# Will this change to a Trainium2 kernel pass its check?

The kernel runs 3 model parts in a row (pe, gru, lumina) on the 8 cores of one Trainium2 chip. It is written with Tile and Bass and kept as a source tree under src/, which a build step joins into one file. The check builds it, runs it in the instruction-level simulator with the race detector on, and compares the outputs with a reference. The source before the change passes.

## The change

~~~diff
--- a/src/lumina/layer.py
+++ b/src/lumina/layer.py
@@ -15,7 +15,7 @@
 def weigh_heads(k, turns, v, early):
     mixed = attention.run(k, turns, v, early.seed, early.make)
     early.keep()
-    output.partials(k, mixed)
+    return output.partials(k, mixed)
 def middle(k, x, idle):
     return output.finish(k, x, idle)
 
--- a/src/lumina/output.py
+++ b/src/lumina/output.py
@@ -24,6 +24,7 @@
         mark = k.pe.mark(product(m, 1))
         spreads.append(reduce.spread(k, m, banks_of(m), mark))
         reduce.send(k, "att", spreads, "nall")
+    return spreads[-2:]
 def finish(k, x_mark, idle):
     nc, sb = k.nc, k.sb
     idle()
--- a/src/lumina/plan.py
+++ b/src/lumina/plan.py
@@ -64,11 +64,9 @@
     ("l_y", V0 + 29696, (P, 12, 32), BF, "l_down", "end"),
     ("l_yn", V0 + 30464, (32, 1536), BF, "l_down", "end"),
 )
-AFTER_TRUNK = ("l_h2all", "l_x2", "l_x2b", "l_c", "l_sq2", "l_rstd", "l_h2", "l_hid", "l_sg", "l_c2", "l_y", "l_yn", "g_yT")
+AFTER_TRUNK = ("l_hid", "l_sg", "l_c2", "l_y", "l_yn")
 def trunk_use(rows):
     return [row[0] for row in rows if row[0] not in AFTER_TRUNK]
-HEADS_USE = ("k_mats", "k_minus", "pe_y0", "g_hT", "g_w_o", "g_b_o", "g_yT", "l_qa", "l_ka", "l_va", "l_m2", "l_PT", "l_lnr", "l_rl", "l_mix", "l_w_o", "l_send", "l_recv")
-MIDDLE_USE = ("k_mats", "k_eps", "g_yT", "g_y1", "l_mod", "l_g2", "l_recv", "l_x2", "l_xT", "l_x2b", "l_c", "l_sq2", "l_rstd", "l_h2", "l_h2all")
 TAIL_USE = (
     "k_mats", "l_mod", "l_recv", "l_x2", "l_h2all", "l_w_gate", "l_w_up", "l_w_down", "l_sg", "l_hid", "l_send", "l_c2", "l_y", "l_yn",
 )
--- a/src/schedule.py
+++ b/src/schedule.py
@@ -17,7 +17,7 @@
     sb = k.sb
     y0, y0_last, y1 = Rows(k, "y0", 160, 896), Rows(k, "y0_last", 160, 128), Rows(k, "y1", 96, 768)
     y2 = [Rows(k, "y2a", 32, 768), Rows(k, "y2b", 32, 768)]
-    with passage(k, "trunk", plan.trunk_use(sb.rows), (), (y0, y0_last, y1)):
+    with passage(k, "trunk", plan.trunk_use(sb.rows), (y0, y0_last, y1)):
         y, last_product, entry, angles = pe.run(k)
         angles.spread(k)
         ones, folded, y0_rows = enter.blank(k), fold.Fold(k), mlp.RowsOf(k, y, banks.of("rows0"))
@@ -46,13 +46,14 @@
         y0_last.send(k, 128, 32, sb.pe_y0n[0:32, 1, 896:1024], (k.act, marks[1]))
         early = gru.Early(k, g)
         k.pe.after(k.pool, blanks)
-        lumina.weigh_heads(k, turns, v, early)
-    def send_early():
-        mark = early.rows()
-        warm(k, banks.of("warm_wo2"), 7)
-        k.x.arrived(k.pool, "att1")
-        y1.send(k, 0, 64, sb.g_y1[0:64, 0], mark)
-    with passage(k, "middle", plan.MIDDLE_USE, (y0, y0_last, y1)):
+        free = lumina.weigh_heads(k, turns, v, early)
+        def send_early():
+            for line, mark in free:
+                k.pe.after(line, mark)
+            mark = early.rows()
+            warm(k, banks.of("warm_wo2"), 7)
+            k.x.arrived(k.pool, "att1")
+            y1.send(k, 0, 64, sb.g_y1[0:64, 0], mark)
         x2 = lumina.middle(k, x, send_early)
         for out in (y0, y0_last, y1):
             out.arrived(k, k.sp)
~~~

## Review

The change merges the middle passage of src/schedule.py into the trunk passage. How does src/schedule.py call passage, and what stood between the old passages?

~~~text
$ cat -n src/schedule.py | sed -n '1,80p'
1	from concourse import mybir
2	from src.common import banks, tables
3	from src.common.results import Rows
4	from src.common.sections import passage
5	from src.common.warm import warm
6	from src.gru import layer as gru
7	from src.gru.output import rows as rows_of
8	from src.lumina import enter, fold, plan, project
9	from src.lumina import layer as lumina
10	from src.lumina import mlp as mlp_of_lumina
11	from src.pe import layer as pe
12	from src.pe import mlp
13	def run(k):
14	    with k.tc.manual_schedule(engines={mybir.EngineType.SP}):
15	        stages(k)
16	def stages(k):
17	    sb = k.sb
18	    y0, y0_last, y1 = Rows(k, "y0", 160, 896), Rows(k, "y0_last", 160, 128), Rows(k, "y1", 96, 768)
19	    y2 = [Rows(k, "y2a", 32, 768), Rows(k, "y2b", 32, 768)]
20	    with passage(k, "trunk", plan.trunk_use(sb.rows), (), (y0, y0_last, y1)):
21	        y, last_product, entry, angles = pe.run(k)
22	        angles.spread(k)
23	        ones, folded, y0_rows = enter.blank(k), fold.Fold(k), mlp.RowsOf(k, y, banks.of("rows0"))
24	        g, late = gru.run(k, entry, lambda: lumina.prefetch_late(k), folded, angles.make)
25	        x, free = enter.norm_and_send(k, g, late, lambda: y0_rows.turn(range(3)))
26	        folded.scale()
27	        folded.weights()
28	        last = rows_of(k, sb.l_xT[:, 0:6], (k.dve, x), banks.of("rows1_late"), sb.g_y1[:, 1], k.act)
29	        y0_rows.turn(range(3, 7))
30	        wide, narrow = y0_rows.copy(slice(0, 896))
31	        for line, mark in free:
32	            k.pe.after(line, mark)
33	        project.seed(k, folded, (0,))
34	        k.pe.after(k.act, last)
35	        mlp.output_chunk(k, y, 7, *last_product())
36	        k.pe.after(k.act, narrow)
37	        project.seed(k, folded, (1,))
38	        blanks = enter.blank_rows(k)
39	        k.x.arrived(k.pool, "nall")
40	        y0.send(k, 0, 128, sb.pe_y0n[:, 0, 0:896], (k.act, wide))
41	        y0.send(k, 128, 32, sb.pe_y0n[0:32, 1, 0:896], (k.act, narrow))
42	        y1.send(k, 64, 32, sb.g_y1[0:32, 1], (k.act, last))
43	        marks = []
44	        turns, v = project.run(k, folded, angles.mark, ones, lambda: marks.extend(mlp.last_rows(k, y, banks.of("rows0_last"))))
45	        y0_last.send(k, 0, 128, sb.pe_y0n[:, 0, 896:1024], (k.act, marks[0]))
46	        y0_last.send(k, 128, 32, sb.pe_y0n[0:32, 1, 896:1024], (k.act, marks[1]))
47	        early = gru.Early(k, g)
48	        k.pe.after(k.pool, blanks)
49	        lumina.weigh_heads(k, turns, v, early)
50	    def send_early():
51	        mark = early.rows()
52	        warm(k, banks.of("warm_wo2"), 7)
53	        k.x.arrived(k.pool, "att1")
54	        y1.send(k, 0, 64, sb.g_y1[0:64, 0], mark)
55	    with passage(k, "middle", plan.MIDDLE_USE, (y0, y0_last, y1)):
56	        x2 = lumina.middle(k, x, send_early)
57	        for out in (y0, y0_last, y1):
58	            out.arrived(k, k.sp)
59	        k.x.arrived(k.sp, "h2b")
60	        warm(k, banks.of("warm_wo2"), 12)
61	        tables.use(k, tables.SILU)
62	    y0.store(k, k.outs[0], 10, slice(0, 896))
63	    y0_last.store(k, k.outs[0], 10, slice(896, 1024))
64	    y1.store(k, k.outs[1], 6)
65	    with passage(k, "tail", plan.TAIL_USE, y2[:1], y2[1:]):
66	        mlp_of_lumina.run(k, x2, lambda part, rows, ready: y2[part].send(k, 0, 32, rows, ready))
67	        k.x.departed(k.pool, k.x.sent)
68	        y2[0].arrived(k, k.sp)
69	    y2[0].store(k, k.outs[2], 2, slice(0, 768))
70	    with passage(k, "last", (), y2[1:]):
71	        y2[1].arrived(k, k.sp)
72	    y2[1].store(k, k.outs[2], 2, slice(768, 1536), (k.nc.sync, k.nc.scalar))
~~~

Lines 20 and 55 of src/schedule.py open two passages, trunk and middle, which become one; line 20 now drops its empty fourth argument. What does passage do at entry and exit, and what does each of its arguments mean?

~~~text
$ cat -n src/common/sections.py | sed -n '1,80p'
1	from contextlib import contextmanager
2	@contextmanager
3	def passage(k, name, uses, rows=(), sends=()):
4	    lines = (k.pe, k.act, k.dve, k.pool) if uses else ()
5	    done = {(r.got, 1): [r.buf[:, :, :]] for r in rows}
6	    if uses:
7	        fin = k.tc.alloc_semaphore(f"fin_{name}")
8	        done[fin, len(lines)] = [*k.sb.whole(uses), *(r.buf[:, :, :] for r in sends)]
9	    with k.tc.tile_critical(name=name, done=done):
10	        yield
11	        for line in lines:
12	            line.after(line, line.n)
13	            line.e.nop().then_inc(fin, 1)
~~~

Which rows, offsets and phases does src/lumina/plan.py give to the tiles that the change takes out of AFTER_TRUNK?

~~~text
$ cat -n src/lumina/plan.py | sed -n '1,80p'
1	from src.common.names import BF, F32, P
2	from src.pe.plan import A0, W_DN
3	W0 = 68608
4	V0 = 4096
5	L0, L1 = A0, A0 + 29184 + 18048
6	ROWS = (
7	    ("l_w_qkv", W0, (P, 12, 576), BF, "down", "l_qkv"),
8	    ("l_w_o", W0 + 13824, (P, 2, 1536), BF, "down", "l_wo"),
9	    ("l_w_mod", W_DN + 32768, (P, 12, 1152), BF, "att", "wo"),
10	    ("l_w_gate", W0 + 47616, (P, 12, 512), BF, "gru", "l_ff"),
11	    ("l_w_up", W0 + 59904, (P, 12, 512), BF, "gru", "l_ff"),
12	    ("l_w_down", W0 + 72192, (P, 4, 1536), BF, "gru", "l_down"),
13	    ("l_silu", 3264, (P, 12), BF, "start", "wo"),
14	    ("l_modown", 3296, (P, 9), F32, "start", "gru"),
15	    ("l_mod", 3360, (P, 8, 9), F32, "start", "end"),
16	    ("l_g1", 3648, (P, 12), F32, "start", "end"),
17	    ("l_g2", 3712, (P, 12), F32, "start", "end"),
18	    ("l_th", 3776, (P, 12), F32, "start", "gru"),
19	    ("l_c0", 3872, (P, 12), F32, "start", "gru"),
20	    ("l_nT", L0 + 25856, (P, 6, 32), BF, "l_in", "l_in"),
21	    ("l_cx", L0 + 26240, (P, 6, 32), F32, "l_in", "l_in"),
22	    ("l_sqx", L0 + 27008, (P, 6, 32), BF, "l_in", "l_in"),
23	    ("l_rx", L0 + 27392, (P, 2, 32), F32, "l_in", "l_in"),
24	    ("l_nall", L0 + 7680, (P, 8, 6, 32), BF, "up", "l_qkv"),
25	    ("l_sh", 3936, (P, 12), BF, "start", "end"),
26	    ("l_brow", W0 + 22272, (P, 576), BF, "gru", "l_qkv"),
27	    ("l_f0", L0 + 5120, (P, 576), F32, "gru", "l_in"),
28	    ("l_f1", L0 + 10752, (P, 576), F32, "gru", "l_in"),
29	    ("l_f2", L0 + 13056, (P, 576), F32, "gru", "l_in"),
30	    ("l_f3", L0 + 15360, (P, 576), F32, "gru", "l_in"),
31	    ("l_f4", L0 + 52480, (P, 576), F32, "gru", "l_in"),
32	    ("l_f5", W0 + 19968, (P, 576), F32, "gru", "l_in"),
33	    ("l_xT", L1, (P, 12, 32), BF, "l_in", "l_wo"),
34	    ("l_angx", W0 + 84480, (P, 8, 2, 32, 2), BF, "gru", "l_in"),
35	    ("l_angn", L0 + 7424, (P, 2, 2, 32), BF, "up", "l_in"),
36	    ("l_cosT", W0 + 86784, (P, 256), BF, "gru", "l_qkv"),
37	    ("l_sinT", W0 + 87296, (P, 256), BF, "gru", "l_qkv"),
38	    ("l_recv", V0, (P, 8, 384), BF, "l_in", "l_down"),
39	    ("l_h2all", V0 + 6144, (P, 8, 12, 32), BF, "l_in", "l_ff"),
40	    ("l_sq", V0 + 18432, (P, 3, 256), BF, "l_qkv", "l_qkv"),
41	    ("l_rs", V0 + 19968, (P, 3, 256), F32, "l_qkv", "l_qkv"),
42	    ("l_ln", V0 + 23040, (P, 3, 256), F32, "l_qkv", "l_qkv"),
43	    ("l_qg", V0 + 26112, (P, 3, 256), BF, "l_qkv", "l_qkv"),
44	    ("l_t1", V0 + 27648, (P, 3, 256), BF, "l_qkv", "l_qkv"),
45	    ("l_t2", V0 + 29184, (P, 3, 256), BF, "l_qkv", "l_qkv"),
46	    ("l_qa", W_DN + 19456, (P, 3, 256), BF, "gru", "l_att"),
47	    ("l_ka", W_DN + 20992, (P, 3, 256), BF, "gru", "l_att"),
48	    ("l_va", W_DN + 22528, (P, 2, 3, 128), BF, "gru", "l_att"),
49	    ("l_PT", V0 + 35328, (P, 3, 2, 256), BF, "l_att", "l_att"),
50	    ("l_lnr", V0 + 38400, (P, 2, 256), F32, "l_att", "l_att"),
51	    ("l_rl", V0 + 40448, (P, 2, 256), F32, "l_att", "l_att"),
52	    ("l_m2", V0 + 42496, (P, 6), BF, "l_att", "l_att"),
53	    ("l_mix", V0 + 42528, (P, 2, 256), BF, "l_in", "l_wo"),
54	    ("l_send", V0 + 43552, (P, 8, 12, 32), BF, "l_wo", "l_down"),
55	    ("l_x2", V0 + 18432, (P, 12, 32), F32, "l_wo", "l_down"),
56	    ("l_x2b", V0 + 19968, (P, 12, 32), BF, "l_wo", "l_wo"),
57	    ("l_c", V0 + 20736, (P, 12, 32), F32, "l_wo", "l_wo"),
58	    ("l_sq2", V0 + 22272, (P, 12, 32), BF, "l_wo", "l_wo"),
59	    ("l_rstd", V0 + 23040, (P, 2, 32), F32, "l_wo", "l_wo"),
60	    ("l_h2", V0 + 23296, (P, 12, 32), BF, "l_wo", "l_wo"),
61	    ("l_hid", V0 + 24064, (P, 4, 256), BF, "l_ff", "l_down"),
62	    ("l_sg", V0 + 26112, (P, 2, 256), F32, "l_ff", "l_ff"),
63	    ("l_c2", V0 + 28160, (P, 12, 32), F32, "l_down", "l_down"),
64	    ("l_y", V0 + 29696, (P, 12, 32), BF, "l_down", "end"),
65	    ("l_yn", V0 + 30464, (32, 1536), BF, "l_down", "end"),
66	)
67	AFTER_TRUNK = ("l_h2all", "l_x2", "l_x2b", "l_c", "l_sq2", "l_rstd", "l_h2", "l_hid", "l_sg", "l_c2", "l_y", "l_yn", "g_yT")
68	def trunk_use(rows):
69	    return [row[0] for row in rows if row[0] not in AFTER_TRUNK]
70	HEADS_USE = ("k_mats", "k_minus", "pe_y0", "g_hT", "g_w_o", "g_b_o", "g_yT", "l_qa", "l_ka", "l_va", "l_m2", "l_PT", "l_lnr", "l_rl", "l_mix", "l_w_o", "l_send", "l_recv")
71	MIDDLE_USE = ("k_mats", "k_eps", "g_yT", "g_y1", "l_mod", "l_g2", "l_recv", "l_x2", "l_xT", "l_x2b", "l_c", "l_sq2", "l_rstd", "l_h2", "l_h2all")
72	TAIL_USE = (
73	    "k_mats", "l_mod", "l_recv", "l_x2", "l_h2all", "l_w_gate", "l_w_up", "l_w_down", "l_sg", "l_hid", "l_send", "l_c2", "l_y", "l_yn",
74	)
~~~

src/schedule.py has weigh_heads at line 49 and middle at line 56. What does src/lumina/output.py do in partials and finish, and which banks and marks does spreads hold?

~~~text
$ cat -n src/lumina/output.py | sed -n '1,80p'
1	from src.common import banks, consts, norm
2	from src.common.names import P
3	from src.common.warm import warm
4	from src.lumina import mod, reduce
5	from src.lumina.config import EPS, GATE_A, KC, OWN, PARTS, SHIFT_M, TOKENS, WIDTH
6	BANKS, BANKS_SUM, BANKS_NORM, BANK_SPARE = (banks.of(n) for n in ("part", "sum", "l_norm", "warm_wo2"))
7	def partials(k, mixed):
8	    nc, sb = k.nc, k.sb
9	    spreads, banks_of = [], lambda m: sb.bank(BANKS[m % 4])[:, 0:TOKENS]
10	    for i in range(2):
11	        k.stream.wait(k.pe, f"l_w_o{i}")
12	    def product(m, chunk):
13	        if m >= 4 and chunk == 0:
14	            k.pe.after(*spreads[m - 4])
15	        for h in ((0, 1), (2,))[chunk]:
16	            k.pe.after(k.dve, mixed[h])
17	        w = sb.l_w_o[:, chunk, m * P : (m + 1) * P]
18	        return nc.tensor.matmul(banks_of(m), lhsT=w, rhs=sb.l_mix[:, chunk], start=chunk == 0, stop=chunk == 1)
19	    for m in range(4):
20	        product(m, 0)
21	    for m in range(KC):
22	        if m >= 4:
23	            product(m, 0)
24	        mark = k.pe.mark(product(m, 1))
25	        spreads.append(reduce.spread(k, m, banks_of(m), mark))
26	        reduce.send(k, "att", spreads, "nall")
27	def finish(k, x_mark, idle):
28	    nc, sb = k.nc, k.sb
29	    idle()
30	    k.dve.after(k.dve, x_mark)
31	    for part, chunks in enumerate(PARTS):
32	        x2 = sb.l_x2[:, chunks]
33	        reduce.gated(k, "att", part, BANKS_SUM[part], GATE_A, x2)
34	        k.dve.mark(nc.vector.tensor_add(sb.l_x2b[:, chunks], x2, sb.l_xT[:, chunks]))
35	        x2_mark = k.dve.mark(nc.vector.tensor_add(x2, x2, sb.l_xT[:, chunks]))
36	    def gather(part, mark):
37	        chunks = PARTS[part]
38	        k.pool.after(k.dve, mark)
39	        k.x.gather(f"h2{'ab'[part]}", sb.l_h2all[:, :, chunks].rearrange("p r c t -> p r (c t)"), sb.l_h2[:, chunks].rearrange("p c t -> p (c t)"), (k.pool, "att1"))
40	    steps = norm.short_norm(
41	        k, x2_mark, sb.l_x2[:, :, :], sb.l_x2b[:, :, :], (k.dve, x2_mark - 1), sb.l_c[:, :, :], sb.l_sq2[:, :, :], sb.l_rstd[:, 1], sb.l_rstd[:, 0], KC, OWN, WIDTH,
42	        consts.eps(k, EPS), BANKS_NORM, sb.l_h2[:, :, :], sb.l_g2[:, :], mod.vector(k, SHIFT_M, 0, KC), PARTS, gather,
43	    )
44	    for count in (4, 8):
45	        next(steps)
46	        warm(k, BANK_SPARE, count)
47	    norm.finish(steps)
48	    return x2_mark
~~~

When uses is not empty, passage ends with a nop on PE, ACT, DVE and Pool that raises fin; partials uses banks part and finish warms warm_wo2. Hazards named: PSUM of the last products overwritten by rows, warm, sums or norm; SBUF of l_x2 to l_h2 at V0+18432 onward; tiles outside a passage's done list; lost waits between engines. Which banks do the rows of src/common/banks.py give, and which overlaps are allowed?

~~~text
$ cat -n src/common/banks.py | sed -n '38,67p'
38	    ("l_v", (6, 7), "l_qkv", "l_qkv", ()),
39	    ("l_score", (0, 1, 2), "l_att", "l_att", ()),
40	    ("l_max", (3, 4, 5), "l_att", "l_att", ()),
41	    ("l_out", (3, 4, 5), "l_att", "l_att", ("l_max",)),
42	    ("l_row", (6, 7), "l_att", "l_att", ()),
43	    ("warm_att", (7,), "l_att", "l_att", ("l_row",)),
44	    ("early", (7,), "l_att", "l_att", ("l_row", "warm_att")),
45	    ("part", (0, 1, 2, 6), "l_wo", "l_wo", ()),
46	    ("sum", (7, 0), "l_wo", "l_wo", ("part",)),
47	    ("rows1_early", (2,), "l_wo", "l_wo", ("part",)),
48	    ("l_norm", (3, 4), "l_wo", "l_wo", ()),
49	    ("warm_wo2", (5,), "l_wo", "l_wo", ()),
50	    ("gate", (0, 2), "l_ff", "l_ff", ()),
51	    ("gated", (1, 6), "l_ff", "l_ff", ()),
52	    ("part2", (3, 4, 5, 7), "l_down", "l_down", ()),
53	    ("sum2", (0, 6), "l_down", "l_down", ()),
54	    ("rows2", (1, 2), "l_down", "l_down", ()),
55	)
56	def checked(rows):
57	    stage, table = STAGES.index, {}
58	    for i, (name, banks, first, last, _) in enumerate(rows):
59	        for other, others, a, b, _ in rows[:i]:
60	            meet = stage(first) <= stage(b) and stage(a) <= stage(last) and set(banks) & set(others)
61	            assert not meet or other in rows[i][4], (other, name)
62	        table[name] = banks
63	    return table
64	TABLE = checked(ROWS)
65	def of(name):
66	    banks = TABLE[name]
67	    return banks[0] if len(banks) == 1 else banks
~~~

Line 45 of src/common/banks.py gives part banks 0, 1, 2, 6; line 46 gives sum 7 and 0, line 47 gives rows1_early 2, line 48 gives l_norm 3 and 4, line 49 gives warm_wo2 5. Product m uses part entry m % 4, so bank 2 is m = 10 and bank 0 is m = 8 at the last turn. Which engine reads each product in spread, and who writes banks 7 and 0 in gated?

~~~text
$ cat -n src/lumina/reduce.py | sed -n '1,80p'
1	from src.common.names import P
2	from src.lumina import mod
3	from src.lumina.config import OWN, PARTS
4	def count(part):
5	    return PARTS[part].stop - PARTS[part].start
6	def spread(k, m, ps, mark):
7	    dst, src = k.sb.l_send[:, :, m], ps.rearrange("p (s t) -> p s t", t=OWN)
8	    line, copy = ((k.act, k.nc.scalar.copy), (k.dve, k.nc.vector.tensor_copy))[m % 2]
9	    line.after(k.pe, mark)
10	    k.x.departed(line, k.send_free)
11	    return line, line.mark(copy(dst, src))
12	def send(k, key, spreads, behind):
13	    for i, chunks in enumerate(PARTS):
14	        if len(spreads) == chunks.stop:
15	            for line, mark in spreads[-2:]:
16	                k.pool.after(line, mark)
17	            dst = k.sb.l_recv[:, :, :].rearrange("p r (m t) -> p r m t", t=OWN)[:, :, chunks].rearrange("p r m t -> p r (m t)")
18	            k.x.scatter(f"{key}{i}", dst, k.sb.l_send[:, :, chunks].rearrange("p s m t -> p s (m t)"), (k.pool, behind))
19	def total(k, key, part, bank):
20	    cols, n = slice(PARTS[part].start * OWN, PARTS[part].stop * OWN), count(part) * OWN
21	    ps = k.sb.bank(bank)[:, 0:n]
22	    k.x.arrived(k.pe, f"{key}{part}")
23	    for r in range(8):
24	        inst = k.nc.tensor.matmul(ps, lhsT=k.sb.k_ident[:, :], rhs=k.sb.l_recv[:, r, cols], start=(r == 0), stop=(r == 7))
25	    return ps.rearrange("p (m t) -> p m t", t=OWN), k.pe.mark(inst)
26	def gated(k, key, part, bank, which, out):
27	    sums, mark = total(k, key, part, bank)
28	    gate = mod.vector(k, which, PARTS[part].start, count(part)).unsqueeze(2).broadcast_to([P, count(part), OWN])
29	    k.dve.after(k.pe, mark)
30	    return k.dve.chain(k.nc.vector.tensor_mul(out, sums, gate))
~~~

Lines 8 and 11 of src/lumina/reduce.py answered: ACT copies even m and DVE odd m, so the two marks in spreads[-2:] are ACT for m = 10 and DVE for m = 11; PE writes banks 7 and 0 in total, after it waits for att arrivals. Where are the lines with after, mark and chain defined?

~~~text
$ grep -rnE 'def (after|mark|chain|arrived|departed|whole|scatter|gather|bank|wait|send|store)\b|^class |alloc_semaphore|tile_critical|passage\(' src
src/main.py:11:class Kern:
src/pe/first.py:12:class First:
src/pe/norm.py:5:class Norm:
src/pe/output.py:6:class Own:
src/pe/layer.py:10:class Loads:
src/pe/mlp.py:59:class RowsOf:
src/pe/project.py:5:class Fold:
src/pe/project.py:33:class Chunks:
src/pe/attention.py:11:class State:
src/gru/output.py:4:class Output:
src/gru/layer.py:16:class Entry:
src/gru/layer.py:35:class Early:
src/gru/steps.py:8:class Steps:
src/schedule.py:20:    with passage(k, "trunk", plan.trunk_use(sb.rows), (), (y0, y0_last, y1)):
src/schedule.py:55:    with passage(k, "middle", plan.MIDDLE_USE, (y0, y0_last, y1)):
src/schedule.py:65:    with passage(k, "tail", plan.TAIL_USE, y2[:1], y2[1:]):
src/schedule.py:70:    with passage(k, "last", (), y2[1:]):
src/common/arena.py:16:class Arena:
src/common/arena.py:28:    def whole(self, names):
src/common/arena.py:31:    def bank(self, first, count=1):
src/common/sections.py:3:def passage(k, name, uses, rows=(), sends=()):
src/common/sections.py:7:        fin = k.tc.alloc_semaphore(f"fin_{name}")
src/common/sections.py:9:    with k.tc.tile_critical(name=name, done=done):
src/common/lines.py:1:class Line:
src/common/lines.py:4:        self.sem = tc.alloc_semaphore(f"line_{name}")
src/common/lines.py:7:    def mark(self, inst):
src/common/lines.py:11:    def chain(self, inst):
src/common/lines.py:15:    def after(self, line, value):
src/common/lines.py:19:class Batch:
src/common/lines.py:21:        self.name, self.sem, self.n = name, tc.alloc_semaphore(f"batch_{name}"), 0
src/common/stream.py:2:class Stream:
src/common/stream.py:5:        self.sems = [tc.alloc_semaphore(f"stream_{i}") for i in range(LANES)]
src/common/stream.py:25:    def wait(self, line, key):
src/common/stream.py:29:    def arrived(self, line, i):
src/common/results.py:2:class Rows:
src/common/results.py:6:        self.got = k.tc.alloc_semaphore(f"got_{name}")
src/common/results.py:7:    def send(self, k, at, n, src, *ready):
src/common/results.py:13:    def arrived(self, k, line):
src/common/results.py:18:    def store(self, k, out, blocks, cols=slice(None), queues=()):
src/common/rope.py:2:class Tables:
(56 lines in all)
~~~

The grep placed the engine lines in src/common/lines.py. How do mark, chain and after count and order instructions?

~~~text
$ cat -n src/common/lines.py | sed -n '1,40p'
1	class Line:
2	    def __init__(self, tc, engine, name):
3	        self.e, self.name = engine, name
4	        self.sem = tc.alloc_semaphore(f"line_{name}")
5	        self.n = 0
6	        self.seen = {}
7	    def mark(self, inst):
8	        inst.then_inc(self.sem, 1)
9	        self.n += 1
10	        return self.n
11	    def chain(self, inst):
12	        value = self.mark(inst)
13	        self.after(self, value)
14	        return value
15	    def after(self, line, value):
16	        if value and self.seen.get(line.name, 0) < value:
17	            self.e.wait_ge(line.sem, value)
18	            self.seen[line.name] = value
19	class Batch:
20	    def __init__(self, tc, name):
21	        self.name, self.sem, self.n = name, tc.alloc_semaphore(f"batch_{name}"), 0
22	    def load(self, engine, out, in_):
23	        engine.dma_start(out=out, in_=in_).then_inc(self.sem, 16)
24	        self.n += 16
25	        return self
26	    def done(self, line):
27	        if line.seen.get(self.name, 0) < self.n:
28	            line.e.wait_ge(self.sem, self.n)
29	            line.seen[self.name] = self.n
~~~

Marks are monotonic per line (lines 7 to 10 of src/common/lines.py). The grep placed Early in src/gru/layer.py at line 35. What do make, keep and rows write, and on which engines?

~~~text
$ cat -n src/gru/layer.py | sed -n '1,80p'
1	from src.common import banks, tables
2	from src.common.lines import Batch
3	from src.common.warm import warm
4	from src.gru import load, output, state, steps
5	def prefetch(k, between):
6	    up = k.up_done
7	    for items, mark in ((load.input_weights(k), up[0]), (load.recurrent_weights(k), up[3]), (between, up[7]), (load.output_weights(k), up[7])):
8	        for key, out, in_ in items:
9	            k.stream.push(key, out, in_, [(k.pe, mark), (k.dve, k.x2_moved)])
10	def small_loads(k, free):
11	    batch = Batch(k.tc, "gru_small")
12	    for line, mark in free:
13	        k.pool.after(line, mark)
14	    load.small(k, batch)
15	    return batch
16	class Entry:
17	    def __init__(self, k, small):
18	        self.k, self.g, self.small, self.blank = k, steps.Steps(), small, state.blank(k)
19	    def chunk(self, c, mark):
20	        if c == 0:
21	            state.first(self.k, self.g, self.small, self.blank)
22	        self.last = mark
23	def run(k, entry, start, fold, angles):
24	    g, late = entry.g, output.Output(k, 2, 1, banks.of("late"))
25	    def seed():
26	        k.pe.after(k.act, fold.rows)
27	        warm(k, banks.of("warm_gru"), 2)
28	        late.seed()
29	    def beside(parts):
30	        return lambda: [part() for part in parts]
31	    fills = {3: (fold.scale, fold.scale), 4: (fold.scale, fold.scale), 5: (fold.scale, fold.keep_shift)}
32	    steps.run(k, g, entry.last, {0: start, 4: beside((angles, fold.shift)), 5: seed}, fills)
33	    tables.use(k, tables.ATTENTION)
34	    return g, late
35	class Early:
36	    def __init__(self, k, g):
37	        self.k, self.g, self.part = k, g, output.Output(k, 0, 2, (banks.of("early"),))
38	    def seed(self, i):
39	        self.part.seed((i,))
40	    def make(self):
41	        self.made = self.part.add(self.g, 0)
42	    def keep(self):
43	        k = self.k
44	        k.act.after(k.pe, self.made)
45	        self.kept = k.act.mark(k.nc.scalar.copy(k.sb.g_yT[:, :, :], self.part.banks[0]))
46	    def rows(self):
47	        k = self.k
48	        return k.act, output.rows(k, k.sb.g_yT[:, :, :], (k.act, self.kept), banks.of("rows1_early"), k.sb.g_y1[:, 0], k.act)
~~~

Early.keep reads bank 7 on ACT before the ACT copy of m = 10. src/lumina/output.py imports norm from src/common and calls short_norm at line 40. Which engines write l_c, l_sq2, l_rstd and l_h2 there, and behind which waits?

~~~text
$ cat -n src/common/norm.py | sed -n '1,80p'
1	from src.common.names import ACT, ALU, P
2	def affine(k, line, out, x, scale, shift):
3	    if line is k.act:
4	        return line.mark(k.nc.scalar.activation(out=out, in_=x, func=ACT.Identity, scale=scale, bias=shift))
5	    return line.mark(k.nc.vector.tensor_scalar(out=out, in0=x, scalar1=scale, scalar2=shift, op0=ALU.mult, op1=ALU.add))
6	def sums(k, parts, bank, n):
7	    ps = k.sb.bank(bank)[:, 0:n]
8	    for i, (part, line, mark) in enumerate(parts):
9	        k.pe.after(line, mark)
10	        inst = k.nc.tensor.matmul(ps, lhsT=k.sb.k_ones[:, :], rhs=part, start=(i == 0), stop=(i == len(parts) - 1))
11	    return k.pe.mark(inst)
12	def root(k, bank, n, mark, width, eps, ln, rstd):
13	    nc = k.nc
14	    k.act.after(k.pe, mark)
15	    m = k.act.mark(nc.scalar.activation(out=ln, in_=k.sb.bank(bank)[:, 0:n], func=ACT.Ln, scale=1.0 / width, bias=eps))
16	    k.act.after(k.act, m)
17	    m = k.act.mark(nc.scalar.activation(out=rstd, in_=ln, func=ACT.Exp, scale=-0.5))
18	    return m
19	def finish(steps):
20	    while True:
21	        try:
22	            next(steps)
23	        except StopIteration as end:
24	            return end.value
25	def feature_norm(k, x, x_mark, parts, c, sq, ln, rstd, chunks, n, width, eps, banks, out, gain, bias):
26	    nc, sb = k.nc, k.sb
27	    total = sums(k, parts, banks[0], n)
28	    mean = sb.bank(banks[0])[:, 0:n].unsqueeze(1).broadcast_to([P, chunks, n])
29	    k.dve.after(k.pe, total)
30	    k.dve.after(k.dve, x_mark)
31	    half, squares, centred = chunks // 2, [], {}
32	    for a, b in ((0, half), (half, chunks)):
33	        centred[a] = k.dve.mark(
34	            nc.vector.scalar_tensor_tensor(out=c[:, a:b], in0=mean[:, a:b], scalar=-1.0 / width, in1=x[:, a:b], op0=ALU.mult, op1=ALU.add)
35	        )
36	        k.act.after(k.dve, centred[a])
37	        m = k.act.mark(nc.scalar.activation(out=sq[:, a:b], in_=c[:, a:b], func=ACT.Square))
38	        squares += [(sq[:, i], k.act, m) for i in range(a, b)]
39	    yield
40	    total = sums(k, squares, banks[1], n)
41	    m = root(k, banks[1], n, total, width, eps, ln, rstd)
42	    yield
43	    k.dve.after(k.act, m)
44	    k.dve.after(k.dve, centred[half])
45	    scaled = [k.dve.mark(nc.vector.tensor_mul(c[:, a:b], c[:, a:b], rstd.unsqueeze(1).broadcast_to([P, half, n]))) for a, b in ((0, half), (half, chunks))]
46	    marks = []
47	    for line, rows in ((k.act, range(half + 1)), (k.dve, range(half + 1, chunks))):
48	        for i in rows:
49	            line.after(k.dve, scaled[i // half])
50	            last = affine(k, line, out[:, i], c[:, i], gain(i), bias(i))
51	        marks.append((line, last))
52	    return marks
53	def short_norm(k, x_mark, x, xb, ready, c, sq, ln, rstd, chunks, n, width, eps, banks, out, gain, bias, parts, follow):
54	    nc, sb = k.nc, k.sb
55	    wide = lambda column: column.unsqueeze(2).broadcast_to([P, column.shape[1], n])
56	    row = lambda ap, count=chunks: ap.unsqueeze(1).broadcast_to([P, count, n])
57	    total = sums(k, [(xb[:, i], *ready) for i in range(chunks)], banks[0], n)
58	    k.dve.after(k.pe, total)
59	    k.dve.after(k.dve, x_mark)
60	    centred = k.dve.chain(nc.vector.scalar_tensor_tensor(out=c, in0=row(sb.bank(banks[0])[:, 0:n]), scalar=-1.0 / width, in1=x, op0=ALU.mult, op1=ALU.add))
61	    k.act.after(k.dve, centred)
62	    squared = k.act.mark(nc.scalar.activation(out=sq, in_=c, func=ACT.Square))
63	    yield
64	    total = sums(k, [(sq[:, i], k.act, squared) for i in range(chunks)], banks[1], n)
65	    m = root(k, banks[1], n, total, width, eps, ln, rstd)
66	    k.dve.after(k.act, squared)
67	    gained = k.dve.mark(nc.vector.tensor_mul(c, c, wide(gain)))
68	    yield
69	    k.dve.after(k.dve, gained)
70	    k.dve.after(k.act, m)
71	    for i, part in enumerate(parts):
72	        k.dve.chain(nc.vector.tensor_mul(c[:, part], c[:, part], row(rstd, part.stop - part.start)))
73	        follow(i, k.dve.mark(nc.vector.tensor_add(out[:, part], c[:, part], wide(bias[:, part]))))
~~~

Lines 57 to 73 of src/common/norm.py order the norm by marks. The tiles l_sq, l_rs and l_ln share V0+18432 onward with l_x2 to l_h2, by lines 40 to 42 and 55 to 60 of src/lumina/plan.py. Which engines read them in src/lumina/project.py?

~~~text
$ cat -n src/lumina/project.py | sed -n '1,80p'
1	from src.common import banks, consts, norm, rope, vectors
2	from src.common.names import ACT, ALU, P
3	from src.lumina.config import EPS, TOKENS, XC
4	BANKS, BANKS_MEAN, BANKS_V = banks.of("pack"), banks.of("mean"), banks.of("l_v")
5	def packs(k):
6	    sb, low, high = k.sb, slice(0, 64), slice(64, 128)
7	    return (
8	        ("lumina_gq", [(low, sb.l_qa[0:64, 0], k.act), (high, sb.l_qa[0:64, 1], k.dve)]),
9	        ("lumina_gk", [(low, sb.l_ka[0:64, 0], k.act), (high, sb.l_ka[0:64, 1], k.dve)]),
10	        ("lumina_gqk", [(low, sb.l_qa[0:64, 2], k.act), (high, sb.l_ka[0:64, 2], k.dve)]),
11	    )
12	def seed(k, fold, tiles):
13	    for i in range(3) if 0 in tiles else ():
14	        fold.seed(k.sb.bank(BANKS[i])[:, 0:TOKENS], i * P, P, True)
15	    for t in tiles:
16	        fold.seed(k.sb.bank(BANKS_V[t])[:, 0:192], 384, 192, False)
17	def product(k, i, fold):
18	    nc, sb = k.nc, k.sb
19	    ps = sb.bank(BANKS[i])[:, 0:TOKENS]
20	    for c in range(XC):
21	        k.pe.after(k.dve, fold.folded[0, c])
22	        inst = nc.tensor.matmul(ps, lhsT=sb.l_w_qkv[:, c, i * P : (i + 1) * P], rhs=sb.l_nall[:, :, c], start=False, stop=(c == XC - 1), skip_group_check=True)
23	    raw = k.pe.mark(inst)
24	    k.act.after(k.pe, raw)
25	    return raw, k.act.mark(nc.scalar.activation(out=sb.l_sq[:, i], in_=ps, func=ACT.Square))
26	def head_norm(k, i, raw, square, gain):
27	    nc, sb = k.nc, k.sb
28	    ms = sb.bank(BANKS_MEAN[i % 2])[:, 0:TOKENS]
29	    k.pe.after(k.act, square)
30	    mean = k.pe.mark(nc.tensor.matmul(ms, lhsT=sb.k_head[:, :], rhs=sb.l_sq[:, i], start=True, stop=True))
31	    m = norm.root(k, BANKS_MEAN[i % 2], TOKENS, mean, 1, consts.eps(k, EPS), sb.l_ln[:, i], sb.l_rs[:, i])
32	    k.dve.after(k.pe, raw)
33	    k.dve.after(k.act, m)
34	    return k.dve.mark(nc.vector.scalar_tensor_tensor(out=sb.l_qg[:, i], in0=sb.bank(BANKS[i])[:, 0:TOKENS], scalar=vectors.col(k, gain), in1=sb.l_rs[:, i], op0=ALU.mult, op1=ALU.mult))
35	def values(k, fold, t):
36	    nc, sb = k.nc, k.sb
37	    ps = sb.bank(BANKS_V[t])[:, 0:192]
38	    for c in range(XC):
39	        k.pe.after(k.dve, fold.folded[1, c])
40	        for i in range(4):
41	            rows = ps[32 * i : 32 * i + 32]
42	            inst = nc.tensor.matmul(rows, lhsT=sb.l_nall[:, 4 * t + i, c], rhs=sb.l_w_qkv[:, c, 384:576], start=False, stop=(c == XC - 1), skip_group_check=True)
43	    k.act.after(k.pe, k.pe.mark(inst))
44	    for head in range(3):
45	        at = 64 * (head % 2)
46	        inst = nc.scalar.copy(sb.l_va[:, t, head, at : at + 64], ps[:, 64 * head : 64 * head + 64])
47	    return k.act.mark(inst)
48	def turn(k, i, mark):
49	    return rope.add(k, mark, BANKS[i], TOKENS, k.sb.l_t1[:, i], k.sb.l_t2[:, i], packs(k)[i][1])
50	def angled(k, i, normed):
51	    sb = k.sb
52	    return rope.products(k, sb.l_qg[:, i], (k.dve, normed), sb.l_cosT[:, :], sb.l_sinT[:, :], sb.l_t1[:, i], sb.l_t2[:, i], None)
53	def run(k, fold, tables, ones, beside):
54	    gains = [gain for gain, _ in packs(k)]
55	    k.dve.after(k.act, tables)
56	    k.act.after(k.pool, ones)
57	    k.x.arrived(k.pe, "nall")
58	    raws, squares, marks, turns = {}, {}, {}, {}
59	    for i in range(2):
60	        raws[i], squares[i] = product(k, i, fold)
61	    marks[0] = angled(k, 0, head_norm(k, 0, raws[0], squares[0], gains[0]))
62	    raws[2], squares[2] = product(k, 2, fold)
63	    marks[1] = angled(k, 1, head_norm(k, 1, raws[1], squares[1], gains[1]))
64	    values(k, fold, 0)
65	    marks[2] = angled(k, 2, head_norm(k, 2, raws[2], squares[2], gains[2]))
66	    turns[0] = turn(k, 0, marks[0])
67	    v = values(k, fold, 1)
68	    beside()
69	    for i in (1, 2):
70	        turns[i] = turn(k, i, marks[i])
71	    return turns, v
~~~

DVE reads l_xT in finish, behind x_mark. Who writes l_xT in src/lumina/enter.py, is the blanks mark that PE awaits at line 48 of src/schedule.py later than those writes, and is x a DVE mark?

~~~text
$ cat -n src/lumina/enter.py | sed -n '1,55p'
1	from src.common import banks, consts, norm, rope
2	from src.common.lines import Batch
3	from src.common.names import ACT, ALU, P
4	from src.lumina import load
5	from src.lumina.config import EPS, GRU_WIDTH, OWN, XC
6	BANK_ANGLES, BANKS_NORM = banks.of("angles"), banks.of("norm_x")
7	def norm_and_send(k, g, late, idle):
8	    nc, sb = k.nc, k.sb
9	    parts, n = [], OWN
10	    for i in range(2):
11	        chunks = slice(3 * i, 3 * i + 3)
12	        k.dve.after(k.pe, late.add(g, i))
13	        x = k.dve.mark(nc.vector.tensor_copy(sb.l_xT[:, chunks], late.banks[i]))
14	        parts += [(sb.l_xT[:, c], k.dve, x) for c in range(3 * i, 3 * i + 3)]
15	    row = lambda ap: ap.unsqueeze(1).broadcast_to([P, XC, n])
16	    k.dve.after(k.pe, norm.sums(k, parts, BANKS_NORM[0], n))
17	    k.dve.after(k.dve, x)
18	    idle()
19	    mean = row(sb.bank(BANKS_NORM[0])[:, 0:n])
20	    centred = k.dve.mark(nc.vector.scalar_tensor_tensor(out=sb.l_cx[:, :, :], in0=mean, scalar=-1.0 / GRU_WIDTH, in1=sb.l_xT[:, 0:XC], op0=ALU.mult, op1=ALU.add))
21	    k.act.after(k.dve, centred)
22	    squared = k.act.mark(nc.scalar.activation(out=sb.l_sqx[:, :, :], in_=sb.l_cx[:, :, :], func=ACT.Square))
23	    total = norm.sums(k, [(sb.l_sqx[:, c], k.act, squared) for c in range(XC)], BANKS_NORM[1], n)
24	    root = norm.root(k, BANKS_NORM[1], n, total, GRU_WIDTH, consts.eps(k, EPS), sb.l_rx[:, 1], sb.l_rx[:, 0])
25	    k.dve.after(k.act, root)
26	    k.dve.after(k.dve, centred)
27	    normed = k.dve.mark(nc.vector.tensor_mul(sb.l_nT[:, :, :], sb.l_cx[:, :, :], row(sb.l_rx[:, 0])))
28	    k.pool.after(k.dve, normed)
29	    k.pool.after(k.pool, k.pool.n)
30	    k.pool.after(k.dve, x)
31	    k.pool.mark(nc.gpsimd.tensor_copy(sb.l_xT[:, XC:], sb.l_xT[:, 0:XC]))
32	    k.x.gather("nall", sb.l_nall[:, :, :, :].rearrange("p r c t -> p r (c t)"), sb.l_nT[:, :, :].rearrange("p c t -> p (c t)"), (k.pool, "mod"))
33	    return x, ((k.act, root), (k.dve, normed))
34	def load_angles(k):
35	    batch = Batch(k.tc, "l_angles")
36	    load.angles(k, batch)
37	    return batch
38	def spread_angles(k, batch):
39	    sb = k.sb
40	    batch.done(k.pool)
41	    k.pool.after(k.pe, k.down_done)
42	    angles = rope.Tables(sb.l_angx, BANK_ANGLES)
43	    return angles.spread(k, [(sb.l_angn[:, i], out[:, :].rearrange("p (c s b) -> p s c b", s=2, b=16)) for i, out in enumerate((sb.l_cosT, sb.l_sinT))])
44	def blank_rows(k):
45	    k.pool.after(k.pool, k.pool.n)
46	    return k.pool.mark(k.nc.gpsimd.memset(k.sb.l_mix[64:128, 1], 0.0))
47	def blank(k):
48	    nc, sb = k.nc, k.sb
49	    k.pool.after(k.pe, k.down_done)
50	    k.pool.after(k.pool, k.pool.n)
51	    nc.gpsimd.memset(sb.l_qa[64:128, :, :], 0.0)
52	    k.pool.chain(nc.gpsimd.memset(sb.l_ka[64:128, :, :], 1.0))
53	    k.pool.chain(nc.gpsimd.memset(sb.l_va[:, :, :, :], 1.0))
54	    return k.pool.mark(nc.gpsimd.memset(sb.l_w_o[64:128, 1], 0.0))
~~~

Line 31 of src/lumina/enter.py shows that Pool copies l_xT[:, XC:], which DVE reads in finish. Lines 44 to 46 answer: blank_rows waits for all earlier Pool marks, so blanks is later than the copy of l_xT. Banks, SBUF reuse, l_xT and done entries were followed; what the own core's att transfer orders was not read in the library. Does the check find a race, a bad read or a hang?

## Verdict

1. The change merges middle into trunk; the wait for all four fin increments between them goes.
2. PSUM: the last products lie in banks 0, 1, 2, 6. PE now awaits ACT for m = 10 and DVE for m = 11 before the bank 2 transposes. Marks rise per line, so the copies of m = 8 and 9 and Early.keep's read of bank 7 are covered.
3. SBUF: l_x2 to l_h2 reuse l_sq, l_rs and l_ln. Their readers in src/lumina/project.py are PE, ACT and DVE; PE awaits ACT and DVE, then DVE awaits PE in gated, and the norm chains ACT.
4. Weightiest: Pool copies l_xT[:, 6:], which DVE reads in finish while x_mark is a DVE mark. blank_rows waits for all Pool marks, PE waits for blanks before attention, and DVE waits for later PE marks. That read stays ordered.
5. fin gets four. trunk_use now lists g_yT and the middle tiles, so done covers them.
6. No wait points backward, so no cycle is seen. Open, but weighed small: library handling of the longer section.

Forecast: passes.

## The check

~~~text
tile_stack_pe_gru_lumina.py: 47 modules, 2190 lines
Relative error of output 0 in the simulator: 2.944e-03
Relative error of output 1 in the simulator: 4.073e-03
Relative error of output 2 in the simulator: 4.555e-03
1 passed
~~~

## What the pass rests on

The check answered that nothing races, reads badly or hangs: 1 passed, with errors of 2.944e-03, 4.073e-03 and 4.555e-03. This patch removes the waits on free at the head of send_early. Does the check then report the ACT read of bank 2 against the transposes of the early rows?

The loop over free in send_early makes PE wait for the ACT copy of product m = 10 and the DVE copy of m = 11. Bank 2 holds product 10 by BANKS[m % 4], and rows1_early transposes into bank 2 next. Without the loop, the newest ACT mark that PE awaited in partials is that of m = 6, and Early.rows asks for the older mark kept. PE should then overwrite bank 2 with no order against the ACT copy of m = 10.

~~~diff
--- a/src/schedule.py
+++ b/src/schedule.py
@@ -48,8 +48,6 @@
         k.pe.after(k.pool, blanks)
         free = lumina.weigh_heads(k, turns, v, early)
         def send_early():
-            for line, mark in free:
-                k.pe.after(line, mark)
             mark = early.rows()
             warm(k, banks.of("warm_wo2"), 7)
             k.x.arrived(k.pool, "att1")
~~~

The build should succeed and the race detector should stop the run with a RaceCondition on PSUM bank 2, between a PE transpose of the early rows and the ACT copy of product 10.

~~~text
tile_stack_pe_gru_lumina.py: 47 modules, 2188 lines
E   concourse.bass_interp.WorkerRaceCondition: Worker process crashed during simulation: 1 (exit code 1), 2 (exit code 1), 3 (exit code 1), 4 (exit code 1), 5 (exit code 1), 6 (exit code 1), 7 (exit code 1), 8 (exit code 1)
E   Worker 1 raised bass_rust.PsumBankConflict: PSUM bank conflict (core 0): Activation READ(psum_banks) and the earlier PE WRITE(psum_banks) both use PSUM bank 2, partitions 0-31, and nothing orders them: the earlier instruction is PE instruction #2209 and engine Activation is only synchronized with PE instructions through #2206. Two engines may not access one 2048-byte PSUM bank within the same 32-partition quadrant at the same time, reads included and whether or not their bytes overlap (here partitions 0-63 on PE and 0-127 on Activation): the bank is one single-ported RAM per partition and the hardware does not arbitrate. On trn2 the NEFF runs to completion and NRT reports TRAINIUM_NC_ERROR_TYPE_PSUM_COLLISION (NRT_EXEC_COMPLETED_WITH_ERR, code 1004), a colliding read can return corrupted data and a colliding Activation or DVE write is mostly dropped; measured for every pairing of a PE write, an Activation read or write and a DVE read or write in one block, clean across quadrants and across banks. Order the two with a semaphore wait, or put them on different banks. (neuron-cc's sc
E   Prior Instruction I-4114 :  PE Matmult out=[dt.bfloat16@psum_banks_set+2048:[[8192, 64], [1, 128]]] in=[dt.bfloat16@timed_kernel/k_mats_101_set:[[512, 128], [1, 128]], dt.bfloat16@timed_kernel/g_yT_176_set:[[384, 128], [1, 64]]] start_tensor_calc=True stop_tensor_calc=True is_transpose=True tile_size=(128, 64) tile_position=(0, 0)  layer=timed_kernel
E   Current Instruction I-4105 : ACT TensorCopy wait:S[line_pe]>=345 out=[dt.bfloat16@timed_kernel/l_send_224_set+320:[[3072, 128], [384, 8], [1, 32]]] in=[dt.float32@psum_banks_set+1024:[[4096, 128], [1, 256]]]  update:S[line_act]++1 layer=timed_kernel
E   Prior WRITE AP: PhysicalAccessPattern(ap=[[8192, 64], [1, 128]], offset=2048, dtype=dt.bfloat16, dynamic_ap_info=None, memref='psum_banks', memsetref='psum_banks_set', shape_register=None, bass_ap=None)
E   Current READ AP: PhysicalAccessPattern(ap=[[4096, 128], [1, 256]], offset=1024, dtype=dt.float32, dynamic_ap_info=None, memref='psum_banks', memsetref='psum_banks_set', shape_register=None, bass_ap=None)
E   Prior Instruction Traceback:
E     File "test_sim_stack_pe_gru_lumina.py", line 1161, in test_tile_stack_pe_gru_lumina
E       _rtest()
E     File "test_sim_stack_pe_gru_lumina.py", line 867, in test_tile_stack_pe_gru_lumina
E       _ret = tile_stack_pe_gru_lumina_kernel(tc, ins, outs)
E     File "src/main.py:36, in tile_stack_pe_gru_lumina_kernel
E       schedule__run(k)
E     File "src/schedule.py:15, in schedule__run
E       schedule__stages(k)
E     File "src/schedule.py:55, in schedule__stages
E       x2 = lumina_layer__middle(k, x, send_early)
E     File "src/lumina/layer.py:20, in lumina_layer__middle
E       return lumina_output__finish(k, x, idle)
E     File "src/lumina/output.py:30, in lumina_output__finish
E       idle()
E     File "src/schedule.py:51, in send_early
E       mark = early.rows()
E     File "src/gru/layer.py:48, in rows
E       return k.act, gru_output__rows(k, k.sb.g_yT[:, :, :], (k.act, self.kept), common_banks__of("rows1_early"), k.sb.g_y1[:, 0], k.act)
E     File "src/gru/output.py:41, in gru_output__rows
E       inst = k.nc.tensor.transpose(ps[:, m * common_names__P : (m + 1) * common_names__P], x[:, m], k.sb.k_ident[:, :])
E   Current Instruction Traceback:
E     File "test_sim_stack_pe_gru_lumina.py", line 1161, in test_tile_stack_pe_gru_lumina
E       _rtest()
E     File "test_sim_stack_pe_gru_lumina.py", line 867, in test_tile_stack_pe_gru_lumina
E       _ret = tile_stack_pe_gru_lumina_kernel(tc, ins, outs)
E     File "src/main.py:36, in tile_stack_pe_gru_lumina_kernel
E       schedule__run(k)
E     File "src/schedule.py:15, in schedule__run
E       schedule__stages(k)
E     File "src/schedule.py:49, in schedule__stages
E       free = lumina_layer__weigh_heads(k, turns, v, early)
E     File "src/lumina/layer.py:18, in lumina_layer__weigh_heads
E       return lumina_output__partials(k, mixed)
...
E       spreads.append(lumina_reduce__spread(k, m, banks_of(m), mark))
E     File "src/lumina/reduce.py:11, in lumina_reduce__spread
E       return line, line.mark(copy(dst, src))
E   (The other workers' errors are in this exception's `raised`, and on stderr.)
1 failed
~~~

## Why

In src/schedule.py, send_early makes PE wait for the two marks that partials in src/lumina/output.py returns: the ACT copy of product 10 and the DVE copy of product 11. Product 10 lies in PSUM bank 2, which the transposes of the early rows overwrite. With both waits the check passed; without them, worker 1 raised PsumBankConflict on bank 2 between a PE transpose and the ACT copy into l_send. That try removed both waits together, so it does not isolate the DVE wait, nor does it test the l_xT, SBUF or done orders.

To carry away: the check passed with a passage boundary between the ACT copy of product 10 and the bank 2 transposes, and with PE waiting on the returned marks inside one passage; it failed when neither stood between them.

Read before the verdict: src/schedule.py:1-80, src/common/sections.py:1-80, src/lumina/plan.py:1-80, src/lumina/output.py:1-80, src/common/banks.py:38-67, src/lumina/reduce.py:1-80, src/common/lines.py:1-40, src/gru/layer.py:1-80, src/common/norm.py:1-80, src/lumina/project.py:1-80, src/lumina/enter.py:1-55.
